# Will this change to a Trainium2 kernel pass its check?

The kernel runs 3 model parts in a row (beit, qwen317, starcoder3) on the 8 cores of one Trainium2 chip. It is written with Tile and Bass and kept as a source tree under src/, which a build step joins into one file. The check builds it, runs it in the instruction-level simulator with the race detector on, and compares the outputs with a reference. The source before the change passes.

## The change

~~~diff
--- a/src/common/mlp.py
+++ b/src/common/mlp.py
@@ -1,15 +1,39 @@
 from src.common import exchange, stream
 from src.common.kit import ACT, BF
 CHUNKS, CHUNK = 3, 256
-SEMS = ("m_u", "m_s", "m_h", "m_d", "m_ed", "m_ea", "p_sent")
+SEMS = ("m_o", "m_u", "m_s", "m_h", "m_t", "m_e", "m_d", "m_ed", "m_ea", "p_sent")
 REMOTE = ("p_in0", "p_in1", "p_in2", "p_in3")
 ROWS = [("m_hid", (128, 2, 6, 128), BF), ("m_silu", (128, 2, CHUNK), BF)]
-def free(k, engine, M, u):
-    if u % CHUNKS == 0 and M.first:
-        engine.wait_ge(k.sem["m_d"], M.before * (u // CHUNKS + 1))
-def down_pe(k, M, a):
+FIRST_BANK = 2
+def order_dve(k, M, a):
+    nc, s = k.nc.vector, k.sem
+    nc.wait_ge(s[f"{M.arrived}{a}"], exchange.LANDED)
+    if M.half and a:
+        nc.wait_ge(s["p_sent"], M.sent)
+    for g in range(M.tiles // 4):
+        out = k.sb(f"{M.input}{a}")[:, 4 * g : 4 * g + 4, :].rearrange("p j (r q) -> p r j q", q=16)
+        src = k.sb(M.gathered)[:, a, :, 64 * g : 64 * g + 64].rearrange("p r (j q) -> p r j q", q=16)
+        nc.tensor_copy(out, src).then_inc(s["m_o"], 1)
+def ordered(k, M, a, j):
+    if j % 4 == 0:
+        k.nc.tensor.wait_ge(k.sem["m_o"], M.order + M.tiles // 4 * a + j // 4 + 1)
+def turn_pe(k, M, u):
+    nc, s, n, a = k.nc.tensor, k.sem, M.unit + u, u // CHUNKS
+    nc.wait_ge(s["m_h"], n + 1)
+    nc.wait_ge(s["m_e"], n)
+    if u % CHUNKS == 0:
+        nc.wait_ge(s["m_ed"], (M.first + M.chunks * a) // 2)
+    for m in range(2):
+        t = nc.transpose(k.bank_bf(4)[:, m * 128 : (m + 1) * 128], k.sb("m_tok")[:, n % 2, m * 128 : (m + 1) * 128], k.sb("ident")[:])
+    t.then_inc(s["m_t"], 1)
+def turn_dve(k, M, u):
+    nc, s, n, a, c = k.nc.vector, k.sem, M.unit + u, u // CHUNKS, u % CHUNKS
+    nc.wait_ge(s["m_t"], n + 1)
+    if c == 0 and M.half:
+        nc.wait_ge(s["m_d"], M.before * (a + 1))
+    nc.tensor_copy(k.sb("m_hid")[:, a, 2 * c : 2 * c + 2, :], k.bank_bf(4)[:, 0:CHUNK].rearrange("p (m t) -> p m t", m=2)).then_inc(s["m_e"], 1)
+def down_pe(k, M, a, last_turn):
     nc, s = k.nc.tensor, k.sem
-    nc.wait_ge(s["m_h"], M.unit + CHUNKS * (a + 1))
     for c in range(M.chunks):
         n = M.first + M.chunks * a + c
         if c >= 4:
@@ -18,9 +42,15 @@
             nc.wait_ge(s["m_ed"], n // 2)
             nc.wait_ge(s["m_ea"], n // 2)
         for m in range(6):
-            if a == 0 and c == 0:
+            if c == 0 and a == 0:
                 stream.landed(k, nc, M.down_load + m)
-            mm = nc.matmul(k.bank(4 + c % 4), k.sb("m_hid")[:, a, m, :], k.sb(M.down)[:, m, c * 512 : (c + 1) * 512], start=m == 0, stop=m == 5)
+            if c == 0 and m == 0:
+                nc.wait_ge(s["m_e"], M.unit + CHUNKS * a + 2)
+            if c == 0 and m == 4:
+                last_turn()
+                nc.wait_ge(s["m_e"], M.unit + CHUNKS * (a + 1))
+            bank = FIRST_BANK if c == 0 else 4 + c % 4
+            mm = nc.matmul(k.bank(bank), k.sb("m_hid")[:, a, m, :], k.sb(M.down)[:, m, c * 512 : (c + 1) * 512], start=m == 0, stop=m == 5)
         mm.then_inc(s["m_d"], 1)
 def down_dve(k, M, a):
     empty(k, k.nc.vector, M, a, 0)
@@ -32,7 +62,7 @@
         engine.wait_ge(s["p_sent"], M.sent)
     for c in range(odd, M.chunks, 2):
         engine.wait_ge(s["m_d"], M.first + M.chunks * a + c + 1)
-        out, ps = k.sb(M.part)[:, a, c * 512 : (c + 1) * 512], k.bank(4 + c % 4)
+        out, ps = k.sb(M.part)[:, a, c * 512 : (c + 1) * 512], k.bank(4 + c % 4 if c else FIRST_BANK)
         if odd:
             engine.activation(out, ps, ACT.Copy).then_inc(s["m_ea"], 1)
         else:
--- a/src/main.py
+++ b/src/main.py
@@ -50,13 +50,13 @@
         k.sem = sems.take(tc, LOCAL, REMOTE)
         used = [n for n in plan.tensors if n not in (*second.FIRST_USED, *third.FIRST_USED, *fourth.FIRST_USED)]
         end1, end2, end3, end4, end5 = (k.sem[f"end{n}"] for n in (1, 2, 3, 4, 5))
-        rank = nc.partition_id([mybir.EngineType.SP, mybir.EngineType.Activation])
         with tc.tile_critical(name="attention", done={(end1, 1): k.memory(used)}):
             first.sp(k)
             first.pe(k)
             first.act(k)
             first.dve(k)
             first.pool(k)
+        rank = nc.partition_id([mybir.EngineType.SP, mybir.EngineType.Activation])
         with tc.tile_critical(name="hidden", done={(end2, 1): k.memory(second.USED), (end2, 2): [k.y0_all[:, :], k.y1_all[:, :]]}):
             second.sp(k)
             second.pe(k)
--- a/src/qwen/mlp.py
+++ b/src/qwen/mlp.py
@@ -1,9 +1,10 @@
-from src.common import exchange, stream
+from src.common import stream
 from src.common.kit import ACT, MUL
-from src.common.mlp import CHUNK, CHUNKS
+from src.common.mlp import CHUNK, CHUNKS, ordered
 from src.qwen import load
 from src.qwen.config import FT
 class M:
+    arrived, gathered, input, tiles, order = "h2_in", "q_h2_all", "q_hx", FT, 0
     down, down_load, part, recv = "q_wdown", load.WDOWN, "q_part", "q_recv"
     unit, half, first, chunks, sent = 0, 0, 0, 4, 32
 def up_pe(k, u):
@@ -11,14 +12,12 @@
     if a == 0:
         stream.landed(k, nc, load.GATE_UP[2 * c])
         stream.landed(k, nc, load.GATE_UP[2 * c + 1])
-    if c == 0:
-        nc.wait_ge(s[f"h2_in{a}"], exchange.LANDED)
     if u >= 2:
         nc.wait_ge(s["m_h"], u - 1)
-    for n in range(4):
-        for j in range(FT):
-            w = k.sb("q_wgu")[:, c, n // 2, j, n % 2 * 128 : n % 2 * 128 + 128]
-            mm = nc.matmul(k.bank(u % 2)[:, n * 128 : (n + 1) * 128], w, k.sb("q_h2_all")[:, a, :, j * 16 : (j + 1) * 16], start=j == 0, stop=j == FT - 1)
+    for j in range(FT):
+        ordered(k, M, a, j)
+        ps = k.bank(u % 2).rearrange("p (n c) -> p n c", n=2)
+        mm = nc.matmul(ps, k.sb(f"q_hx{a}")[:, j, :], k.sb("q_wgu")[:, c, :, j, :], start=j == 0, stop=j == FT - 1)
     mm.then_inc(s["m_u"], 1)
 def up_act(k, u):
     nc, s = k.nc.scalar, k.sem
@@ -27,8 +26,9 @@
         nc.wait_ge(s["m_h"], u - 1)
     nc.activation(k.sb("m_silu")[:, u % 2, :], k.bank(u % 2)[:, 0:CHUNK], ACT.Silu).then_inc(s["m_s"], 1)
 def up_dve(k, u):
-    nc, s, a, c = k.nc.vector, k.sem, u // CHUNKS, u % CHUNKS
+    nc, s = k.nc.vector, k.sem
     nc.wait_ge(s["m_s"], u + 1)
-    out = k.sb("m_hid")[:, a, 2 * c : 2 * c + 2, :].rearrange("p m t -> p (m t)")
-    nc.tensor_tensor(out, k.bank(u % 2)[:, CHUNK : 2 * CHUNK], k.sb("m_silu")[:, u % 2, :], MUL).then_inc(s["m_h"], 1)
+    if u >= 2:
+        nc.wait_ge(s["m_t"], u - 1)
+    nc.tensor_tensor(k.sb("m_tok")[:, u % 2, :], k.bank(u % 2)[:, CHUNK : 2 * CHUNK], k.sb("m_silu")[:, u % 2, :], MUL).then_inc(s["m_h"], 1)
 
--- a/src/qwen/plan.py
+++ b/src/qwen/plan.py
@@ -18,10 +18,12 @@
     recv2, _ = stack(W2, ("q_recv", (128, 2, 2048), BF))
     wide, _ = stack(ACTS, ("q_h_all", (128, 2, 8, 256), BF), ("q_h2_all", (128, 2, 8, 256), BF))
     turned = stack(ACTS + 8_192, ("q_hT0", (128, 16, 128), BF))[0] + stack(ACTS + 30_720, ("q_hT1", (128, 16, 128), BF))[0]
+    inputs, _ = stack(ACTS + 28_672, ("q_hx0", (128, 16, 128), BF), ("q_hx1", (128, 16, 128), BF))
+    tok, _ = stack(TAIL + 64, ("m_tok", (128, 2, 256), BF))
     part, _ = stack(ACTS, ("q_part", (128, 2, 2048), BF))
     acts, end = stack(ACTS + 40_960, ("q_x1T", (128, 2, 256), F32), ("q_h2T", (128, 2, 256), BF), ("q_y1T", (128, 2, 384), BF), ("q_y1", (128, 2, 256), BF),
                       *mlp.ROWS, ("r_sq", (128, 2, 256), F32), ("r_g", (128, 2, 384), F32), ("r_tok", (128, 2, 64), F32), ("r_rs", (128, 2, 16), F32),
                       ("s_mom", (128, 2, 48), F32), ("s_h", (128, 2, 384), BF))
     assert end <= ACTS + 58_880, end - ACTS
-    return weights + early + attn + attn2 + attn3 + attn4 + recv + recv2 + wide + turned + part + acts
+    return weights + early + attn + attn2 + attn3 + attn4 + recv + recv2 + wide + turned + inputs + tok + part + acts
 
--- a/src/sections/second.py
+++ b/src/sections/second.py
@@ -5,26 +5,33 @@
 from src.star import mlp as s_mlp
 from src.star import norm as s_norm
 Q, S = q_mlp.M, s_mlp.M
-FIRST_USED = ("q_recv", "q_y1T", "q_y1", "m_hid", "m_silu", "s_mom", "s_t", "s_h", "s_h_all", "s_wup", "s_wdown", "s_bd", "s_res", "s_part", "s_recv", "s_xa", "s_xb", "s_xr")
-USED = (*FIRST_USED, "b_y0", "ident", "pick", "ones32", "twos32", "eps5", "eps6", "warm", "vecs2", "q_h2_all", "q_wgu", "q_wdown", "q_part", "q_x1T",
+FIRST_USED = ("q_hx0", "q_hx1", "m_tok", "s_hx0", "s_hx1", "s_bup", "q_recv", "q_y1T", "q_y1", "m_hid", "m_silu", "s_mom", "s_t", "s_h", "s_h_all", "s_wup", "s_wdown", "s_bd", "s_res", "s_part", "s_recv", "s_xa", "s_xb", "s_xr")
+USED = (*FIRST_USED, "b_y0", "ident", "pick", "ones", "ones32", "twos32", "eps5", "eps6", "warm", "vecs2", "q_h2_all", "q_wgu", "q_wdown", "q_part", "q_x1T",
         "r_sq", "r_g", "r_tok", "r_rs")
 def pe(k):
-    for u in (0, 1, 2):
-        q_mlp.up_pe(k, u)
-    mlp.down_pe(k, Q, 0)
+    q_mlp.up_pe(k, 0)
+    q_mlp.up_pe(k, 1)
+    mlp.turn_pe(k, Q, 0)
+    q_mlp.up_pe(k, 2)
+    mlp.turn_pe(k, Q, 1)
+    mlp.down_pe(k, Q, 0, lambda: mlp.turn_pe(k, Q, 2))
     q_mlp.up_pe(k, 3)
     s_norm.sum_pe(k, 0)
     q_mlp.up_pe(k, 4)
     s_norm.total_pe(k, 0)
+    mlp.turn_pe(k, Q, 3)
     q_mlp.up_pe(k, 5)
-    mlp.down_pe(k, Q, 1)
+    mlp.turn_pe(k, Q, 4)
+    mlp.down_pe(k, Q, 1, lambda: mlp.turn_pe(k, Q, 5))
+    s_mlp.up_pe(k, 0)
     s_norm.rows_pe(k, 0)
-    s_mlp.up_pe(k, 0)
     s_mlp.up_pe(k, 1)
     s_norm.sum_pe(k, 1)
+    mlp.turn_pe(k, S, 0)
     s_mlp.up_pe(k, 2)
     s_norm.total_pe(k, 1)
-    mlp.down_pe(k, S, 0)
+    mlp.turn_pe(k, S, 1)
+    mlp.down_pe(k, S, 0, lambda: mlp.turn_pe(k, S, 2))
     s_norm.rows_pe(k, 1)
 def act(k):
     k.warm("Silu", 3)
@@ -49,21 +56,35 @@
     mlp.down_act(k, S, 0)
     s_norm.rows_act(k, 1)
 def dve(k):
-    for u in (0, 1, 2):
-        q_mlp.up_dve(k, u)
+    mlp.order_dve(k, Q, 0)
+    q_mlp.up_dve(k, 0)
+    mlp.order_dve(k, Q, 1)
+    q_mlp.up_dve(k, 1)
+    mlp.turn_dve(k, Q, 0)
+    q_mlp.up_dve(k, 2)
+    mlp.turn_dve(k, Q, 1)
+    mlp.turn_dve(k, Q, 2)
     mlp.down_dve(k, Q, 0)
     q_mlp.up_dve(k, 3)
     s_norm.out_dve(k, 0)
     q_mlp.up_dve(k, 4)
+    mlp.turn_dve(k, Q, 3)
     s_norm.moments_dve(k, 0)
     s_norm.norm_dve(k, 0)
+    q_mlp.up_dve(k, 5)
+    mlp.turn_dve(k, Q, 4)
+    mlp.turn_dve(k, Q, 5)
     s_norm.order_dve(k, 0)
-    q_mlp.up_dve(k, 5)
+    mlp.order_dve(k, S, 0)
     mlp.down_dve(k, Q, 1)
     s_norm.out_dve(k, 1)
+    mlp.turn_dve(k, S, 0)
     s_norm.moments_dve(k, 1)
     s_norm.norm_dve(k, 1)
+    mlp.turn_dve(k, S, 1)
+    mlp.turn_dve(k, S, 2)
     s_norm.order_dve(k, 1)
+    mlp.order_dve(k, S, 1)
     mlp.down_dve(k, S, 0)
 def pool(k):
     b_tail.rows_pool(k)
--- a/src/sections/third.py
+++ b/src/sections/third.py
@@ -2,19 +2,24 @@
 from src.star import mlp as s_mlp
 S = s_mlp.M
 FIRST_USED = ("s_y2", "y2_sb0")
-USED = ("spread", "vecs2", "m_hid", "s_h_all", "s_wup", "s_wdown", "s_part", "s_recv", "s_res", *FIRST_USED)
+USED = ("spread", "ident", "ones", "m_hid", "m_tok", "s_hx1", "s_bup", "s_wup", "s_wdown", "s_part", "s_recv", "s_res", *FIRST_USED)
 def pe(k):
     s_mlp.up_pe(k, 3)
     s_mlp.up_pe(k, 4)
+    mlp.turn_pe(k, S, 3)
     s_mlp.sum_pe(k, 0)
     s_mlp.up_pe(k, 5)
-    mlp.down_pe(k, S, 1)
+    mlp.turn_pe(k, S, 4)
+    mlp.down_pe(k, S, 1, lambda: mlp.turn_pe(k, S, 5))
 def act(k):
     for u in (3, 4, 5):
         s_mlp.up_act(k, u)
     mlp.down_act(k, S, 1)
 def dve(k):
+    mlp.turn_dve(k, S, 3)
     s_mlp.rows_dve(k, 0)
+    mlp.turn_dve(k, S, 4)
+    mlp.turn_dve(k, S, 5)
     mlp.down_dve(k, S, 1)
 def pool(k):
     s_mlp.rows_pool(k, 0)
--- a/src/star/load.py
+++ b/src/star/load.py
@@ -3,7 +3,8 @@
 from src.qwen.load import END as QWEN_END
 WUP = QWEN_END
 LATE = WUP + CHUNKS
-BDOWN = LATE + 1
+BUP = LATE + 1
+BDOWN = BUP + 1
 WDOWN = BDOWN + 1
 END = WDOWN + 2 * CHUNKS
 LAST = 23
@@ -13,10 +14,11 @@
         at = slice(c * CHUNK, (c + 1) * CHUNK)
         out.append((k.sb("s_wup")[:, 0:LAST, at], up[:, 0:LAST, at], (("u_m", 4), ("h2_in0", 16))))
     out.append((k.sb("s_wup")[:, LAST, :], up[:, LAST, :], (("x_p", 3),)))
+    out.append((k.sb("s_bup")[0:1, :], k.ins["starcoder3_b_up"][:].unsqueeze(0), (("m_o", 8),)))
     bias = k.ins["starcoder3_b_down"][:].rearrange("(j c) -> j c", j=8)
     out.append((k.sb("s_bd")[:], bias.unsqueeze(1).to_broadcast([8, 16, 384]), None))
     down = rows(k, "starcoder3_w_down")
-    windows = (("m_u", 4), ("p_in0", 16)), (("m_u", 5), ("h3_in0", 16)), (("m_u", 6), ("p_in1", 16))
+    windows = (("m_u", 4), ("p_in0", 16)), (("m_u", 5),), (("m_u", 6), ("p_in1", 16))
     for m in range(2 * CHUNKS):
         out.append((k.sb("s_wdown")[:, m, :], down[:, m, :], windows[m // 2]))
     assert len(out) == END - WUP
--- a/src/star/mlp.py
+++ b/src/star/mlp.py
@@ -1,13 +1,13 @@
-from src.common import exchange, mlp, stream
-from src.common.consts import column
+from src.common import exchange, stream
 from src.common.kit import ACT, ADD
-from src.common.mlp import CHUNK, CHUNKS
+from src.common.mlp import CHUNK, CHUNKS, ordered
 from src.star import load
 from src.star.config import FT
 SEMS = ("z_b", "z_p", "z_y")
 REMOTE = ("y2_in0", "y2_in1")
 BLOCK = 384
 class M:
+    arrived, gathered, input, tiles, order = "h3_in", "s_h_all", "s_hx", FT, 8
     down, down_load, part, recv = "s_wdown", load.WDOWN, "s_part", "s_recv"
     unit, half, first, chunks, sent = 6, 2, 8, 6, 64
     before = 4
@@ -16,21 +16,20 @@
     if a == 0:
         stream.landed(k, nc, load.WUP + c)
         stream.landed(k, nc, load.LATE)
-    if c == 0:
-        nc.wait_ge(s[f"h3_in{a}"], exchange.LANDED)
+    if u == 0:
+        stream.landed(k, nc, load.BUP)
     nc.wait_ge(s["m_h"], n - 1)
-    for m in range(2):
-        for j in range(FT):
-            w = k.sb("s_wup")[:, j, c * CHUNK + m * 128 : c * CHUNK + m * 128 + 128]
-            mm = nc.matmul(k.bank(n % 2)[:, m * 128 : (m + 1) * 128], w, k.sb("s_h_all")[:, a, :, j * 16 : (j + 1) * 16], start=j == 0, stop=j == FT - 1)
+    ps = k.bank(n % 2)[:, 0:CHUNK]
+    nc.matmul(ps, k.sb("ones")[0:1, :], k.sb("s_bup")[0:1, c * CHUNK : (c + 1) * CHUNK], start=True, stop=False)
+    for j in range(FT):
+        ordered(k, M, a, j)
+        mm = nc.matmul(ps, k.sb(f"s_hx{a}")[:, j, :], k.sb("s_wup")[:, j, c * CHUNK : (c + 1) * CHUNK], start=False, stop=j == FT - 1)
     mm.then_inc(s["m_u"], 1)
 def up_act(k, u):
-    nc, s, a, c, n = k.nc.scalar, k.sem, u // CHUNKS, u % CHUNKS, M.unit + u
-    mlp.free(k, nc, M, u)
+    nc, s, n = k.nc.scalar, k.sem, M.unit + u
     nc.wait_ge(s["m_u"], n + 1)
-    for m in (2 * c, 2 * c + 1):
-        op = nc.activation(k.sb("m_hid")[:, a, m, :], k.bank(n % 2)[:, m % 2 * 128 : m % 2 * 128 + 128], ACT.Gelu_apprx_tanh, bias=column(k, "starcoder3_b_up", m))
-    op.then_inc(s["m_h"], 1)
+    nc.wait_ge(s["m_t"], n - 1)
+    nc.activation(k.sb("m_tok")[:, n % 2, :], k.bank(n % 2)[:, 0:CHUNK], ACT.Gelu_apprx_tanh).then_inc(s["m_h"], 1)
 def bias_pool(k, a):
     nc, s = k.nc.gpsimd, k.sem
     stream.landed(k, nc, load.BDOWN)
@@ -39,7 +38,7 @@
 def sum_pe(k, a):
     nc, s, recv = k.nc.tensor, k.sem, k.sb("s_recv")[:, a, :]
     nc.wait_ge(s[f"p_in{2 + a}"], exchange.LANDED)
-    nc.wait_ge(*((s["z_y"], 1) if a else (s["f_d"], 12)))
+    nc.wait_ge(*((s["z_y"], 1) if a else (s["f_rows"], 4)))
     for j in range(8):
         sel = k.sb("spread")[:, 112 - 16 * j : 240 - 16 * j]
         mm = nc.matmul(k.bank(3)[:, 0:BLOCK], sel, recv[:, j * BLOCK : (j + 1) * BLOCK], start=j == 0, stop=j == 7)
--- a/src/star/norm.py
+++ b/src/star/norm.py
@@ -9,7 +9,7 @@
 def sum_pe(k, a):
     nc, s = k.nc.tensor, k.sem
     nc.wait_ge(s[f"p_in{a}"], exchange.LANDED)
-    nc.wait_ge(*((s["f_d"], 4) if a else (s["root"], ROOT_STAR)))
+    nc.wait_ge(*((s["f_rows"], 2) if a else (s["root"], ROOT_STAR)))
     rows.add_up(k, k.bank(3), k.sb("q_recv")[:, a, :], WRAP).then_inc(s["f_p"], 1)
 def out_dve(k, a):
     nc, s, y1 = k.nc.vector, k.sem, k.sb("q_y1T")[:, a, 0:256]
@@ -34,7 +34,7 @@
     nc.wait_ge(s["f_x"], 2 * a + 1)
     nc.tensor_copy(k.sb("s_xb")[:].rearrange("p (t j q) -> p t j q", t=3, q=16), y1.rearrange("p (j t q) -> p t j q", t=3, q=16)).then_inc(s["f_x"], 1)
 def rows_pe(k, a):
-    nc, s, ps = k.nc.tensor, k.sem, k.bank_bf(2)
+    nc, s, ps = k.nc.tensor, k.sem, k.bank_bf(3)
     nc.wait_ge(s["f_x"], 2 * a + 2)
     for n in range(5):
         src = k.sb("s_xa")[:, n * 128 : (n + 1) * 128] if n < 2 else k.sb("s_xb")[:, (n - 2) * 128 : (n - 1) * 128]
@@ -48,8 +48,8 @@
 def rows_act(k, a):
     nc, s = k.nc.scalar, k.sem
     nc.wait_ge(s["f_p"], 3 * a + 3)
-    nc.activation(k.sb("q_y1")[:, a, :], k.bank_bf(2)[:, 0:ROWS], ACT.Copy).then_inc(s["f_rows"], 1)
-    nc.activation(k.sb("s_xr")[:, a, :], k.bank_bf(2)[:, ROWS : ROWS + RES], ACT.Copy).then_inc(s["f_rows"], 1)
+    nc.activation(k.sb("q_y1")[:, a, :], k.bank_bf(3)[:, 0:ROWS], ACT.Copy).then_inc(s["f_rows"], 1)
+    nc.activation(k.sb("s_xr")[:, a, :], k.bank_bf(3)[:, ROWS : ROWS + RES], ACT.Copy).then_inc(s["f_rows"], 1)
 def rows_pool(k, a):
     k.nc.gpsimd.wait_ge(k.sem["f_rows"], 2 * a + 1)
     def place(rank):
--- a/src/star/plan.py
+++ b/src/star/plan.py
@@ -12,5 +12,6 @@
     assert end <= ACTS
     wide, end = stack(ACTS + 16_384, ("s_h_all", (128, 2, 8, 384), BF), ("s_part", (128, 2, 3072), BF))
     assert end == ACTS + 40_960
-    return up + recv + down + outs + wide
+    inputs = stack(ACTS + 8_192, ("s_hx0", (128, 24, 128), BF), ("s_bup", (1, 768), BF))[0] + stack(ACTS, ("s_hx1", (128, 24, 128), BF))[0]
+    return up + recv + down + outs + wide + inputs
 
~~~

## Review

The change adds tiles q_hx0, q_hx1, m_tok, s_hx0, s_hx1 and s_bup and new semaphores. At which offsets do the tiles of the qwen part lie, and which of them share bytes with the new q_hx and m_tok?

~~~text
$ cat -n src/qwen/plan.py | sed -n '1,26p'
1	from src.common import mlp
2	from src.common.arena import stack
3	from src.common.kit import BF, F32
4	from src.common.layout import ACTS, TAIL, W1, W2
5	def plan():
6	    weights, end = stack(W2, ("q_wqkv", (128, 16, 512), BF), ("q_wo", (128, 2, 2048), BF), ("q_wgu", (128, 3, 2, 16, 256), BF), ("q_wdown", (128, 6, 2048), BF))
7	    assert end == ACTS
8	    early, end = stack(TAIL, ("q_ss", (16, 2), F32), ("q_ss_all", (128, 2), F32), ("q_cs", (128, 2, 2, 64), BF), ("q_gn", (128, 2, 128), BF))
9	    attn, end = stack(ACTS + 20_480, ("q_un", (128, 2, 512), F32), ("q_rope", (128, 4, 3, 64), F32), ("q_qk", (128, 2, 3, 128), BF), ("q_qkT", (128, 2, 3, 128), BF))
10	    assert end == ACTS + 30_720
11	    attn2, end = stack(ACTS + 34_816, ("q_junk", (128, 3, 128), BF), ("q_v", (128, 2, 128), BF), ("q_p", (128, 2, 2, 256), BF), ("q_pT", (128, 2, 4, 128), BF),
12	                       ("q_small", (128, 64), F32))
13	    assert end <= ACTS + 40_960
14	    attn3, end = stack(ACTS + 45_568, ("b_hg", (128, 2, 256), BF), ("q_mixT", (128, 2, 2, 128), BF))
15	    attn4, end = stack(ACTS + 49_152, ("q_tab", (128, 2, 4, 3, 64), F32))
16	    recv, end = stack(W1 + 35_328, ("q_recv_o", (128, 2, 2048), BF))
17	    assert end == W2
18	    recv2, _ = stack(W2, ("q_recv", (128, 2, 2048), BF))
19	    wide, _ = stack(ACTS, ("q_h_all", (128, 2, 8, 256), BF), ("q_h2_all", (128, 2, 8, 256), BF))
20	    turned = stack(ACTS + 8_192, ("q_hT0", (128, 16, 128), BF))[0] + stack(ACTS + 30_720, ("q_hT1", (128, 16, 128), BF))[0]
21	    part, _ = stack(ACTS, ("q_part", (128, 2, 2048), BF))
22	    acts, end = stack(ACTS + 40_960, ("q_x1T", (128, 2, 256), F32), ("q_h2T", (128, 2, 256), BF), ("q_y1T", (128, 2, 384), BF), ("q_y1", (128, 2, 256), BF),
23	                      *mlp.ROWS, ("r_sq", (128, 2, 256), F32), ("r_g", (128, 2, 384), F32), ("r_tok", (128, 2, 64), F32), ("r_rs", (128, 2, 16), F32),
24	                      ("s_mom", (128, 2, 48), F32), ("s_h", (128, 2, 384), BF))
25	    assert end <= ACTS + 58_880, end - ACTS
26	    return weights + early + attn + attn2 + attn3 + attn4 + recv + recv2 + wide + turned + part + acts
~~~

In the star part of the placement, at which offsets do s_wup, s_recv, s_wdown, s_h_all and s_part lie beside the new s_hx0, s_hx1 and s_bup?

~~~text
$ cat -n src/star/plan.py | sed -n '1,15p'
1	from src.common.arena import stack
2	from src.common.kit import BF, F32
3	from src.common.layout import ACTS, W1, W2
4	def plan():
5	    up, end = stack(W1, ("s_wup", (128, 24, 768), BF), ("s_bd", (128, 384), BF), ("s_res", (128, 2, 384), F32),
6	                    ("s_xa", (128, 256), BF), ("s_xb", (128, 384), BF), ("s_xr", (128, 2, 384), BF))
7	    assert end <= W2
8	    recv, end = stack(W2 + 8_192, ("s_recv", (128, 2, 3072), BF), ("s_y2", (128, 2, 384), BF), ("s_t", (128, 2, 256), F32))
9	    assert end <= W2 + 24_576
10	    down, _ = stack(W2 + 24_576, ("s_wdown", (128, 6, 3072), BF))
11	    outs, end = stack(W2 + 73_728, ("y2_sb0", (128, 8, 384), BF), ("y2_sb1", (128, 8, 384), BF))
12	    assert end <= ACTS
13	    wide, end = stack(ACTS + 16_384, ("s_h_all", (128, 2, 8, 384), BF), ("s_part", (128, 2, 3072), BF))
14	    assert end == ACTS + 40_960
15	    return up + recv + down + outs + wide
~~~

Both plans import stack from src/common/arena.py. How does stack advance the offset?

~~~text
$ cat -n src/common/arena.py | sed -n '1,24p'
1	from concourse import mybir
2	from src.common.kit import F32
3	SIZE = 212_832
4	def nbytes(shape, dtype):
5	    n = mybir.dt.size(dtype)
6	    for d in shape[1:]:
7	        n *= d
8	    return n
9	class Arena:
10	    def __init__(self, nc, slab, base, psum):
11	        self.nc, self.slab, self.base, self.psum, self.tensors = nc, slab, base, psum, {}
12	    def place(self, plan):
13	        for name, shape, dtype, offset in plan:
14	            assert offset % 32 == 0 and offset + nbytes(shape, dtype) <= SIZE, (name, offset, nbytes(shape, dtype))
15	            assert name not in self.tensors, name
16	            self.tensors[name] = self.nc.alloc_sbuf_tensor_at(name, list(shape), dtype, offset=self.base + offset)
17	def stack(offset, *rows):
18	    plan = []
19	    for name, shape, dtype in rows:
20	        plan.append((name, shape, dtype, offset))
21	        offset += -(-nbytes(shape, dtype) // 32) * 32
22	    return plan, offset
23	def psum_tensor(nc):
24	    return nc.alloc_psum_tensor("psum_all", [128, 8 * 512], F32)
~~~

Stack rounds to 32 bytes: q_hx0 and q_hx1 (4096 bytes each) would fill ACTS+28672 to 36864, inside s_part; s_hx0 lies inside q_h2_all at ACTS+8192; s_hx1 at ACTS lies inside q_part and q_h_all; m_tok lies on q_cs and q_gn. Hazards opened: these shared bytes, the m_o, m_e and m_t counts, and banks 2 to 4. What does the shared exchange of partial sums wait for?

~~~text
$ cat -n src/common/mlp.py | sed -n '1,44p'
1	from src.common import exchange, stream
2	from src.common.kit import ACT, BF
3	CHUNKS, CHUNK = 3, 256
4	SEMS = ("m_u", "m_s", "m_h", "m_d", "m_ed", "m_ea", "p_sent")
5	REMOTE = ("p_in0", "p_in1", "p_in2", "p_in3")
6	ROWS = [("m_hid", (128, 2, 6, 128), BF), ("m_silu", (128, 2, CHUNK), BF)]
7	def free(k, engine, M, u):
8	    if u % CHUNKS == 0 and M.first:
9	        engine.wait_ge(k.sem["m_d"], M.before * (u // CHUNKS + 1))
10	def down_pe(k, M, a):
11	    nc, s = k.nc.tensor, k.sem
12	    nc.wait_ge(s["m_h"], M.unit + CHUNKS * (a + 1))
13	    for c in range(M.chunks):
14	        n = M.first + M.chunks * a + c
15	        if c >= 4:
16	            nc.wait_ge(s["m_ea" if c % 2 else "m_ed"], (n - 4) // 2 + 1)
17	        elif c == 0 and n:
18	            nc.wait_ge(s["m_ed"], n // 2)
19	            nc.wait_ge(s["m_ea"], n // 2)
20	        for m in range(6):
21	            if a == 0 and c == 0:
22	                stream.landed(k, nc, M.down_load + m)
23	            mm = nc.matmul(k.bank(4 + c % 4), k.sb("m_hid")[:, a, m, :], k.sb(M.down)[:, m, c * 512 : (c + 1) * 512], start=m == 0, stop=m == 5)
24	        mm.then_inc(s["m_d"], 1)
25	def down_dve(k, M, a):
26	    empty(k, k.nc.vector, M, a, 0)
27	def down_act(k, M, a):
28	    empty(k, k.nc.scalar, M, a, 1)
29	def empty(k, engine, M, a, odd):
30	    s = k.sem
31	    if M.sent:
32	        engine.wait_ge(s["p_sent"], M.sent)
33	    for c in range(odd, M.chunks, 2):
34	        engine.wait_ge(s["m_d"], M.first + M.chunks * a + c + 1)
35	        out, ps = k.sb(M.part)[:, a, c * 512 : (c + 1) * 512], k.bank(4 + c % 4)
36	        if odd:
37	            engine.activation(out, ps, ACT.Copy).then_inc(s["m_ea"], 1)
38	        else:
39	            engine.tensor_copy(out, ps).then_inc(s["m_ed"], 1)
40	def down_pool(k, M, a):
41	    nc, s, n = k.nc.gpsimd, k.sem, M.first + M.chunks * (a + 1)
42	    nc.wait_ge(s["m_ed"], n // 2)
43	    nc.wait_ge(s["m_ea"], n // 2)
44	    exchange.scatter(k, k.sb(M.recv)[:, a, :], k.sb(M.part)[:, a, :], "R (S q) c -> S (R q) c", f"p_in{M.half + a}", "p_sent")
~~~

The same hazards need the order on each engine; the change rewrites the engine lists. What stands ahead of and behind each new step on PE, Activation, Vector and Pool in the second section?

~~~text
$ cat -n src/sections/second.py | sed -n '1,80p'
1	from src.beit import tail as b_tail
2	from src.common import exchange, mlp, stream
3	from src.qwen import mlp as q_mlp
4	from src.star import load as s_load
5	from src.star import mlp as s_mlp
6	from src.star import norm as s_norm
7	Q, S = q_mlp.M, s_mlp.M
8	FIRST_USED = ("q_recv", "q_y1T", "q_y1", "m_hid", "m_silu", "s_mom", "s_t", "s_h", "s_h_all", "s_wup", "s_wdown", "s_bd", "s_res", "s_part", "s_recv", "s_xa", "s_xb", "s_xr")
9	USED = (*FIRST_USED, "b_y0", "ident", "pick", "ones32", "twos32", "eps5", "eps6", "warm", "vecs2", "q_h2_all", "q_wgu", "q_wdown", "q_part", "q_x1T",
10	        "r_sq", "r_g", "r_tok", "r_rs")
11	def pe(k):
12	    for u in (0, 1, 2):
13	        q_mlp.up_pe(k, u)
14	    mlp.down_pe(k, Q, 0)
15	    q_mlp.up_pe(k, 3)
16	    s_norm.sum_pe(k, 0)
17	    q_mlp.up_pe(k, 4)
18	    s_norm.total_pe(k, 0)
19	    q_mlp.up_pe(k, 5)
20	    mlp.down_pe(k, Q, 1)
21	    s_norm.rows_pe(k, 0)
22	    s_mlp.up_pe(k, 0)
23	    s_mlp.up_pe(k, 1)
24	    s_norm.sum_pe(k, 1)
25	    s_mlp.up_pe(k, 2)
26	    s_norm.total_pe(k, 1)
27	    mlp.down_pe(k, S, 0)
28	    s_norm.rows_pe(k, 1)
29	def act(k):
30	    k.warm("Silu", 3)
31	    for u in (0, 1, 2):
32	        q_mlp.up_act(k, u)
33	    mlp.down_act(k, Q, 0)
34	    q_mlp.up_act(k, 3)
35	    s_norm.out_act(k, 0)
36	    q_mlp.up_act(k, 4)
37	    s_norm.root_act(k, 0)
38	    k.warm("Silu", 6)
39	    q_mlp.up_act(k, 5)
40	    mlp.down_act(k, Q, 1)
41	    s_norm.rows_act(k, 0)
42	    k.warm("Gelu_apprx_tanh", 4)
43	    for u in (0, 1):
44	        s_mlp.up_act(k, u)
45	    s_norm.out_act(k, 1)
46	    s_mlp.up_act(k, 2)
47	    s_norm.root_act(k, 1)
48	    k.warm("Gelu_apprx_tanh", 5)
49	    mlp.down_act(k, S, 0)
50	    s_norm.rows_act(k, 1)
51	def dve(k):
52	    for u in (0, 1, 2):
53	        q_mlp.up_dve(k, u)
54	    mlp.down_dve(k, Q, 0)
55	    q_mlp.up_dve(k, 3)
56	    s_norm.out_dve(k, 0)
57	    q_mlp.up_dve(k, 4)
58	    s_norm.moments_dve(k, 0)
59	    s_norm.norm_dve(k, 0)
60	    s_norm.order_dve(k, 0)
61	    q_mlp.up_dve(k, 5)
62	    mlp.down_dve(k, Q, 1)
63	    s_norm.out_dve(k, 1)
64	    s_norm.moments_dve(k, 1)
65	    s_norm.norm_dve(k, 1)
66	    s_norm.order_dve(k, 1)
67	    mlp.down_dve(k, S, 0)
68	def pool(k):
69	    b_tail.rows_pool(k)
70	    mlp.down_pool(k, Q, 0)
71	    s_norm.norm_pool(k, 0)
72	    mlp.down_pool(k, Q, 1)
73	    s_norm.rows_pool(k, 0)
74	    s_mlp.bias_pool(k, 0)
75	    s_norm.norm_pool(k, 1)
76	    mlp.down_pool(k, S, 0)
77	    s_norm.rows_pool(k, 1)
78	    s_mlp.bias_pool(k, 1)
79	def sp(k):
80	    sp = k.nc.sync
~~~

The star norm moves its rows from bank 2 to bank 3 and replaces f_d by f_rows in one wait. Which steps read and write bank 3 and bank 2 in this file, and what increments f_d, f_p, f_x and f_rows?

~~~text
$ cat -n src/star/norm.py | sed -n '1,80p'
1	from src.common import exchange, rows
2	from src.common.consts import column
3	from src.common.counts import ROOT_STAR, STAT_STAR
4	from src.common.kit import ACT, ADD, FREE, MUL, SUB
5	from src.star.config import D, FT, WRAP
6	SEMS = ("f_p", "f_d", "f_sq", "f_x", "f_rows")
7	REMOTE = ("h3_in0", "h3_in1", "y1_in")
8	ROWS, RES = 256, 384
9	def sum_pe(k, a):
10	    nc, s = k.nc.tensor, k.sem
11	    nc.wait_ge(s[f"p_in{a}"], exchange.LANDED)
12	    nc.wait_ge(*((s["f_d"], 4) if a else (s["root"], ROOT_STAR)))
13	    rows.add_up(k, k.bank(3), k.sb("q_recv")[:, a, :], WRAP).then_inc(s["f_p"], 1)
14	def out_dve(k, a):
15	    nc, s, y1 = k.nc.vector, k.sem, k.sb("q_y1T")[:, a, 0:256]
16	    nc.wait_ge(s["f_p"], 3 * a + 1)
17	    nc.tensor_tensor(y1, k.bank(3)[:, 0:256], k.sb("q_x1T")[:, a, :], ADD).then_inc(s["f_d"], 1)
18	    nc.wait_ge(s["f_d"], 8 * a + 1)
19	    tok = k.sb("r_tok")[:, a, :].rearrange("p (h s q) -> p s h q", h=2, q=16)
20	    halves = y1.rearrange("p (h n q) -> p h q n", h=2, q=16)
21	    nc.tensor_reduce(tok[:, 0, :, :], halves, axis=FREE, op=ADD)
22	    nc.wait_ge(s["f_sq"], a + 1)
23	    nc.tensor_reduce(tok[:, 1, :, :], k.sb("r_sq")[:, a, :].rearrange("p (h n q) -> p h q n", h=2, q=16), axis=FREE, op=ADD).then_inc(s["stat"], 1)
24	def out_act(k, a):
25	    nc, s = k.nc.scalar, k.sem
26	    nc.wait_ge(s["f_d"], 8 * a + 1)
27	    nc.activation(k.sb("r_sq")[:, a, :], k.sb("q_y1T")[:, a, 0:256], ACT.Square).then_inc(s["f_sq"], 1)
28	def order_dve(k, a):
29	    nc, s, y1 = k.nc.vector, k.sem, k.sb("q_y1T")[:, a, :]
30	    nc.tensor_copy(y1[:, 256:384], y1[:, 0:128]).then_inc(s["f_x"], 1)
31	    if a:
32	        nc.wait_ge(s["f_rows"], 2)
33	    nc.tensor_copy(k.sb("s_xa")[:].rearrange("p (t j q) -> p t j q", t=2, q=16), y1[:, 0:256].rearrange("p (j t q) -> p t j q", t=2, q=16))
34	    nc.wait_ge(s["f_x"], 2 * a + 1)
35	    nc.tensor_copy(k.sb("s_xb")[:].rearrange("p (t j q) -> p t j q", t=3, q=16), y1.rearrange("p (j t q) -> p t j q", t=3, q=16)).then_inc(s["f_x"], 1)
36	def rows_pe(k, a):
37	    nc, s, ps = k.nc.tensor, k.sem, k.bank_bf(2)
38	    nc.wait_ge(s["f_x"], 2 * a + 2)
39	    for n in range(5):
40	        src = k.sb("s_xa")[:, n * 128 : (n + 1) * 128] if n < 2 else k.sb("s_xb")[:, (n - 2) * 128 : (n - 1) * 128]
41	        t = nc.transpose(ps[:, n * 128 : (n + 1) * 128], src, k.sb("ident")[:])
42	    t.then_inc(s["f_p"], 1)
43	def total_pe(k, a):
44	    nc, s, tok = k.nc.tensor, k.sem, k.sb("r_tok")[:, a, :]
45	    nc.wait_ge(s["stat"], STAT_STAR + a + 1)
46	    nc.matmul(k.bank(3)[:, 256:288], k.sb("twos32")[:].to_broadcast([128, 128]), tok[:, 0:32], start=True, stop=False)
47	    nc.matmul(k.bank(3)[:, 256:288], k.sb("ones32")[:].to_broadcast([128, 128]), tok[:, 32:64], start=False, stop=True).then_inc(s["f_p"], 1)
48	def rows_act(k, a):
49	    nc, s = k.nc.scalar, k.sem
50	    nc.wait_ge(s["f_p"], 3 * a + 3)
51	    nc.activation(k.sb("q_y1")[:, a, :], k.bank_bf(2)[:, 0:ROWS], ACT.Copy).then_inc(s["f_rows"], 1)
52	    nc.activation(k.sb("s_xr")[:, a, :], k.bank_bf(2)[:, ROWS : ROWS + RES], ACT.Copy).then_inc(s["f_rows"], 1)
53	def rows_pool(k, a):
54	    k.nc.gpsimd.wait_ge(k.sem["f_rows"], 2 * a + 1)
55	    def place(rank):
56	        return k.y1_all[a * 128 + 16 * rank : a * 128 + 16 * rank + 16, :].rearrange("q (j c) -> j q c", j=8)
57	    exchange.to_first(k, [(place, k.sb("q_y1")[:, a, :])], "y1_in")
58	def moments_dve(k, a):
59	    nc, s, ps = k.nc.vector, k.sem, k.bank(3)
60	    mean, sq, var = (k.sb("s_mom")[:, a, n * 16 : (n + 1) * 16] for n in range(3))
61	    nc.wait_ge(s["f_p"], 3 * a + 2)
62	    nc.tensor_scalar(mean, ps[:, 256:272], 1.0 / D, 0.0, MUL, ADD).then_inc(s["f_d"], 1)
63	    nc.wait_ge(s["f_d"], 8 * a + 2)
64	    nc.tensor_tensor(sq, mean, mean, MUL).then_inc(s["f_d"], 1)
65	    nc.wait_ge(s["f_d"], 8 * a + 3)
66	    nc.scalar_tensor_tensor(var, ps[:, 272:288], 1.0 / D, sq, MUL, SUB).then_inc(s["f_d"], 1)
67	def root_act(k, a):
68	    nc, s = k.nc.scalar, k.sem
69	    nc.wait_ge(s["f_d"], 8 * a + 4)
70	    nc.activation(k.sb("r_rs")[:, a, :], k.sb("s_mom")[:, a, 32:48], ACT.Sqrt, bias=k.sb("eps5")[:]).then_inc(s["root"], 1)
71	def norm_dve(k, a):
72	    nc, s, rs, y1 = k.nc.vector, k.sem, k.sb("r_rs")[:, a, :], k.sb("q_y1T")[:, a, 0:256]
73	    t, g, h = k.sb("s_t")[:, a, :], k.sb("r_g")[:, a, :], k.sb("s_h")[:, a, :]
74	    nc.tensor_tensor(rows.tiles(t), rows.tiles(y1), rows.each_tile(k.sb("s_mom")[:, a, 0:16], WRAP), SUB).then_inc(s["f_d"], 1)
75	    nc.wait_ge(s["root"], ROOT_STAR + a + 1)
76	    nc.reciprocal(rs, rs).then_inc(s["flip"], 1)
77	    nc.wait_ge(s["flip"], ROOT_STAR + a + 1)
78	    nc.wait_ge(s["f_d"], 8 * a + 5)
79	    nc.tensor_tensor(rows.tiles(t), rows.tiles(t), rows.each_tile(rs, WRAP), MUL).then_inc(s["f_d"], 1)
80	    nc.wait_ge(s["f_d"], 8 * a + 6)
~~~

The load list gains an entry with the wait m_o at 8 and loses the h3_in0 wait. Which waits does each load carry in the old list, and in what order do they stand?

~~~text
$ cat -n src/star/load.py | sed -n '1,23p'
1	from src.beit.load import rows
2	from src.common.mlp import CHUNK, CHUNKS
3	from src.qwen.load import END as QWEN_END
4	WUP = QWEN_END
5	LATE = WUP + CHUNKS
6	BDOWN = LATE + 1
7	WDOWN = BDOWN + 1
8	END = WDOWN + 2 * CHUNKS
9	LAST = 23
10	def loads(k):
11	    out, up = [], rows(k, "starcoder3_w_up")
12	    for c in range(CHUNKS):
13	        at = slice(c * CHUNK, (c + 1) * CHUNK)
14	        out.append((k.sb("s_wup")[:, 0:LAST, at], up[:, 0:LAST, at], (("u_m", 4), ("h2_in0", 16))))
15	    out.append((k.sb("s_wup")[:, LAST, :], up[:, LAST, :], (("x_p", 3),)))
16	    bias = k.ins["starcoder3_b_down"][:].rearrange("(j c) -> j c", j=8)
17	    out.append((k.sb("s_bd")[:], bias.unsqueeze(1).to_broadcast([8, 16, 384]), None))
18	    down = rows(k, "starcoder3_w_down")
19	    windows = (("m_u", 4), ("p_in0", 16)), (("m_u", 5), ("h3_in0", 16)), (("m_u", 6), ("p_in1", 16))
20	    for m in range(2 * CHUNKS):
21	        out.append((k.sb("s_wdown")[:, m, :], down[:, m, :], windows[m // 2]))
22	    assert len(out) == END - WUP
23	    return out
~~~

The load entries name a wait list or None. How does src/common/stream.py issue them, in which queue, and what does landed wait for?

~~~text
$ cat -n src/common/stream.py | sed -n '1,15p'
1	from src.common.sems import RING
2	RUN = 512
3	def names():
4	    return [f"ring{n}" for n in range(RING)]
5	def issue(k, loads, first, first_short=1 << 30):
6	    sp = k.nc.sync
7	    for n, (out, src, credit) in enumerate(loads, first):
8	        if n >= RING:
9	            sp.wait_ge(k.sem[f"ring{n % RING}"], 16 * (n // RING))
10	        long = n >= first_short and len(src.shape) == 2 and src.shape[1] > RUN
11	        for name, count in credit or ():
12	            sp.wait_ge(k.sem[name], count)
13	        sp.dma_start(out=out, in_=src, max_dma_last_dim=RUN if long else None).then_inc(k.sem[f"ring{n % RING}"], 16)
14	def landed(k, engine, n):
15	    engine.wait_ge(k.sem[f"ring{n % RING}"], 16 * (n // RING + 1))
~~~

m_o reaches 8 once both input copies of the qwen part are done, and s_bup lies in q_h2_all. q_h2_all, q_cs and q_gn in the first section are open. What stands in the second half of src/sections/first.py, in particular the Vector and Pool lists and the place where end1 is counted?

~~~text
$ cat -n src/sections/first.py | sed -n '76,141p'
76	        q_oproj.rows_act(k, a)
77	def dve(k):
78	    consts.dve(k)
79	    b_ln1.zeros_dve(k)
80	    b_ln1.dve(k)
81	    consts.dve_late(k)
82	    b_load.small_dve(k)
83	    b_attn.dve(k)
84	    b_oproj.dve(k)
85	    for a in range(5):
86	        b_mlp.down_dve(k, a)
87	        if a in (2, 3):
88	            b_tail.reduce_dve(k, a - 2)
89	            b_tail.gain_dve(k, a - 2)
90	    q_qkv.order_dve(k, 0)
91	    q_qkv.order_dve(k, 1)
92	    q_qkv.root_dve(k, 0)
93	    q_qkv.root_dve(k, 1)
94	    q_qkv.rotate_dve(k, 0)
95	    q_attn.turn_dve(k, 0)
96	    q_attn.soft_dve(k, 0)
97	    for a in (2, 3, 4):
98	        b_tail.reduce_dve(k, a)
99	    q_attn.norm_dve(k, 0)
100	    q_attn.weights_dve(k, 0)
101	    q_attn.mix_dve(k, 0)
102	    q_qkv.rotate_dve(k, 1)
103	    q_oproj.empty_dve(k, 0)
104	    q_attn.turn_dve(k, 1)
105	    q_attn.soft_dve(k, 1)
106	    q_attn.norm_dve(k, 1)
107	    q_attn.weights_dve(k, 1)
108	    q_attn.mix_dve(k, 1)
109	    q_oproj.empty_dve(k, 1)
110	    for a in (0, 1):
111	        q_oproj.rows_dve(k, a)
112	        q_oproj.norm_dve(k, a)
113	def pool(k):
114	    consts.pool(k)
115	    b_fold.scale_pool(k)
116	    b_oproj.residual_pool(k)
117	    b_attn.pool(k)
118	    b_oproj.pool(k)
119	    q_load.tables_pool(k)
120	    for a in range(5):
121	        b_mlp.down_pool(k, a)
122	        if a in (2, 3):
123	            b_tail.early_pool(k, a - 2)
124	        if a in (3, 4):
125	            b_tail.square_pool(k, a - 3)
126	    q_qkv.value_pool(k, 0)
127	    q_qkv.value_pool(k, 1)
128	    for a in (0, 1):
129	        q_oproj.empty_pool(k, a)
130	    for a in (0, 1):
131	        q_oproj.norm_pool(k, a)
132	def sp(k):
133	    stream.issue(k, b_load.first_loads(k), 0)
134	    consts.loads(k, k.nc.sync, 1)
135	    consts.loads(k, k.nc.sync, 2)
136	    stream.issue(k, b_load.loads(k, k.nc.sync.partition_id()), b_load.SMALL)
137	    q_load.small_sp(k)
138	    stream.issue(k, q_load.loads(k), b_load.END, b_load.END)
139	    for name, count in (("x_p", 4), ("t_a", 9), ("root", counts.ROOT_QMLP + 2), ("x_d", 6), ("h2_in0", 16)):
140	        k.nc.sync.wait_ge(k.sem[name], count)
141	    k.nc.sync.nop().then_inc(k.sem["end1"], 1)
~~~

The Vector list of the first section ends with q_oproj.rows_dve and norm_dve, and Pool with norm_pool. Where do the h2 sends stand in src/qwen/oproj.py, and what do they wait for?

~~~text
$ cat -n src/qwen/oproj.py | sed -n '1,72p'
1	from src.common import exchange, rows, stream
2	from src.common.consts import column
3	from src.common.counts import ROOT_QMLP, STAT_QMLP
4	from src.common.kit import ACT, ADD, FREE, MUL
5	from src.qwen import load
6	from src.qwen.config import D, FT
7	SEMS = ("x_o", "x_ed", "x_ea", "x_p", "x_d", "x_sq")
8	REMOTE = ("o_in0", "o_in1", "h2_in0", "h2_in1")
9	def pe(k, a, c0=0, c1=4):
10	    nc, s = k.nc.tensor, k.sem
11	    if a == 0 and c0 == 0:
12	        stream.landed(k, nc, load.WO)
13	    nc.wait_ge(s["q_me"], a + 1)
14	    if a:
15	        nc.wait_ge(s["x_ed"], 2)
16	        nc.wait_ge(s["x_ea"], 2)
17	    for c in range(c0, c1):
18	        if a == 0 and c < 2:
19	            nc.wait_ge(s["q_pe"], 1)
20	        for g in range(2):
21	            mm = nc.matmul(k.bank(4 + c), k.sb("q_mixT")[:, a, g, :], k.sb("q_wo")[:, g, c * 512 : (c + 1) * 512], start=g == 0, stop=g == 1)
22	        mm.then_inc(s["x_o"], 1)
23	def empty_dve(k, a):
24	    for c in (0, 2):
25	        k.nc.vector.wait_ge(k.sem["x_o"], 4 * a + c + 1)
26	        k.nc.vector.tensor_copy(k.sb("q_part")[:, a, c * 512 : (c + 1) * 512], k.bank(4 + c)).then_inc(k.sem["x_ed"], 1)
27	def empty_act(k, a):
28	    for c in (1, 3):
29	        k.nc.scalar.wait_ge(k.sem["x_o"], 4 * a + c + 1)
30	        k.nc.scalar.activation(k.sb("q_part")[:, a, c * 512 : (c + 1) * 512], k.bank(4 + c), ACT.Copy).then_inc(k.sem["x_ea"], 1)
31	def empty_pool(k, a):
32	    nc, s = k.nc.gpsimd, k.sem
33	    nc.wait_ge(s["x_ed"], 2 * a + 2)
34	    nc.wait_ge(s["x_ea"], 2 * a + 2)
35	    exchange.scatter(k, k.sb("q_recv_o")[:, a, :], k.sb("q_part")[:, a, :], "R (S q) c -> S (R q) c", f"o_in{a}", "p_sent")
36	def sum_pe(k, a):
37	    nc, s = k.nc.tensor, k.sem
38	    nc.wait_ge(s[f"o_in{a}"], exchange.LANDED)
39	    if a == 0:
40	        nc.wait_ge(s["q_ex"], 4)
41	    else:
42	        nc.wait_ge(s["root"], ROOT_QMLP + 1)
43	    rows.add_up(k, k.bank(3), k.sb("q_recv_o")[:, a, :], FT).then_inc(s["x_p"], 1)
44	def square_pe(k, a):
45	    nc, s = k.nc.tensor, k.sem
46	    nc.wait_ge(s["stat"], STAT_QMLP + a + 1)
47	    nc.matmul(k.bank(3)[:, 256:272], k.sb("ones32")[:].to_broadcast([128, 128]), k.sb("r_tok")[:, a, 0:16], start=True, stop=True).then_inc(s["x_p"], 1)
48	def rows_dve(k, a):
49	    nc, s, x1 = k.nc.vector, k.sem, k.sb("q_x1T")[:, a, :]
50	    nc.wait_ge(s["x_p"], 2 * a + 1)
51	    y0 = k.sb("b_y0T")[:, a, :].unsqueeze(1).to_broadcast([128, 2, 128])
52	    nc.tensor_tensor(x1.rearrange("p (n c) -> p n c", n=2), k.bank(3)[:, 0:256].rearrange("p (n c) -> p n c", n=2), y0, ADD).then_inc(s["x_d"], 1)
53	    nc.wait_ge(s["x_d"], 3 * a + 1)
54	    gain = rows.each_token(column(k, "qwen317_g_m", 0, FT), FT)
55	    nc.tensor_tensor(rows.tiles(k.sb("r_g")[:, a, 0:256]), rows.tiles(x1), gain, MUL).then_inc(s["x_d"], 1)
56	    nc.wait_ge(s["x_sq"], a + 1)
57	    nc.tensor_reduce(k.sb("r_tok")[:, a, 0:16], rows.by_token(k.sb("r_sq")[:, a, :]), axis=FREE, op=ADD).then_inc(s["stat"], 1)
58	def rows_act(k, a):
59	    nc, s = k.nc.scalar, k.sem
60	    nc.wait_ge(s["x_d"], 3 * a + 1)
61	    nc.activation(k.sb("r_sq")[:, a, :], k.sb("q_x1T")[:, a, :], ACT.Square).then_inc(s["x_sq"], 1)
62	    nc.wait_ge(s["x_p"], 2 * a + 2)
63	    nc.activation(k.sb("r_rs")[:, a, :], k.bank(3)[:, 256:272], ACT.Sqrt, bias=k.sb("eps6")[:], scale=1.0 / D).then_inc(s["root"], 1)
64	def norm_dve(k, a):
65	    nc, s, rs = k.nc.vector, k.sem, k.sb("r_rs")[:, a, :]
66	    nc.wait_ge(s["root"], ROOT_QMLP + a + 1)
67	    nc.reciprocal(rs, rs).then_inc(s["flip"], 1)
68	    nc.wait_ge(s["flip"], ROOT_QMLP + a + 1)
69	    nc.tensor_tensor(rows.tiles(k.sb("q_h2T")[:, a, :]), rows.tiles(k.sb("r_g")[:, a, 0:256]), rows.each_tile(rs, FT), MUL).then_inc(s["x_d"], 1)
70	def norm_pool(k, a):
71	    k.nc.gpsimd.wait_ge(k.sem["x_d"], 3 * a + 3)
72	    exchange.spread(k, k.sb("q_h2_all")[:, a, :, :], k.sb("q_h2T")[:, a, :], "R p c -> S p R c", f"h2_in{a}", "sent")
~~~

From which load onward does the sync queue of the second section issue, and what does it wait for before end2?

~~~text
$ cat -n src/sections/second.py | sed -n '79,86p'
79	def sp(k):
80	    sp = k.nc.sync
81	    stream.issue(k, s_load.loads(k), s_load.WUP, s_load.WUP)
82	    for name, count in (("m_ed", 7), ("m_ea", 7), ("f_p", 6)):
83	        sp.wait_ge(k.sem[name], count)
84	    sp.nop().then_inc(k.sem["end2"], 1)
85	    exchange.first_waits(k, sp, {"y0_in": 5, "y1_in": 2})
86	    sp.nop().then_inc(k.sem["end2"], 1)
~~~

SP issues from WUP in list order, so BUP keeps its ring slot, and end2 waits for m_ed 7, m_ea 7 and f_p 6. The sends and their p_sent counts are open: M.sent is 32 and 64, while the order step now waits p_sent for s_hx1. How does exchange count p_sent, LANDED and the first waits?

~~~text
$ cat -n src/common/exchange.py | sed -n '1,27p'
1	from concourse.replica_groups import get_dma_mask_from_physical, logical_to_physical_core_id
2	from src.common.kit import CORES
3	LANDED, SENT = 16, 16
4	ENGINES = (16, 16, 16, 16, 8, 8, 8, 8)
5	FIRST = sum(ENGINES)
6	def spread(k, out, src, pattern, landed, sent, **sizes):
7	    k.nc.gpsimd.remote_dma_broadcast_einops(out, src, k.sem[landed], k.sem[sent], repeat=pattern, sizes=sizes or None)
8	def scatter(k, out, src, pattern, landed, sent, **sizes):
9	    k.nc.gpsimd.remote_dma_broadcast_einops(out, src, k.sem[landed], k.sem[sent], rearrange=pattern, sizes=sizes or None)
10	def to_first(k, sends, landed):
11	    for arm in k.nc.gpsimd.switch_core_id(n=128):
12	        rank = arm.logical % CORES
13	        first = logical_to_physical_core_id(arm.logical - rank, arm.node_id_4)
14	        engines = get_dma_mask_from_physical(arm.pa.phys, first)
15	        assert engines.bit_count() == ENGINES[rank], (arm, rank)
16	        for out, src in sends:
17	            k.nc.gpsimd.remote_dma(out(rank), src, k.sem[landed], k.sem["first_sent"], pid=first % CORES, routing_id=arm.pa.rid, dma_engine_mask=engines)
18	def first_waits(k, engine, landed, sent=0):
19	    for arm in engine.switch_core_id(n=128):
20	        rank = arm.logical % CORES
21	        if sent:
22	            engine.wait_ge(k.sem["first_sent"], sent * ENGINES[rank])
23	        if rank == 0:
24	            for name, count in landed.items():
25	                engine.wait_ge(k.sem[name], count * FIRST)
26	        elif not sent:
27	            engine.nop()
~~~

Two oproj and two mlp scatters of 16 give p_sent 64. No count or cycle was found that fires.

## Verdict

1. The change copies inputs to q_hx and s_hx on Vector, swaps matmul operands, transposes m_tok through bank 4, puts the first down block in bank 2 and rows in bank 3.
2. Memory: s_bup (ACTS+14336) and s_hx0 (ACTS+8192) lie in q_h2_all. s_bup waits m_o 8; s_hx0 follows the copies on Vector behind m_t. s_hx1 lies in q_part and waits p_sent 64, four sends of 16. q_hx lies in s_part, written after m_d 9, behind the qwen steps on PE. m_tok equals q_cs plus q_gn, first-section tiles under end1.
3. s_wdown loses h3_in0; rows 2 and 3 (W2+36864 to 49152) lie in q_wgu blocks 0 and 1, read before m_u 5.
4. Bank 4: turns wait m_e and, per half, m_ed 0, 2, 4 or 7; block 4 follows m_e 9 or 12. Bank 2 waits m_ed. Bank 3: rows wait f_x, the sums whose wait the change replaces wait f_rows 2 or 4.
5. Counts: m_h passes from Vector to Activation only after rows_act, behind order_dve and up_dve(5).
6. Heaviest risk, deadlock: order_dve(S,0) precedes down_dve(Q,1), but h3_in0 needs norm_pool(0), ahead of down_pool(Q,1); down_pe(Q,1) does not need that emptying. rows_pe(0) behind up_pe(S,0) is likewise free of a cycle.
7. Open but light: one-row DMA and one-row matmul, rank move.

Forecast: passes.

## The check

~~~text
tile_stack_beit_qwen317_starcoder3.py: 37 modules, 1734 lines
Relative error of output 0 in the simulator: 3.366e-03
Relative error of output 1 in the simulator: 4.791e-03
Relative error of output 2 in the simulator: 5.373e-03
1 passed
~~~

## What the pass rests on

The check agreed: one test passed with relative errors from 0.0034 to 0.0054. The single bank 4 for all transposes of turn_pe rests on its m_e wait, since for the second turn m_h 2 comes from up_dve(1), which Vector runs ahead of turn_dve(0). What does the check report once this one wait is removed?

The m_e wait in turn_pe keeps PE from writing the next transposes into bank 4 until Vector has copied the previous ones into m_hid. Without it, turn_pe(Q, 1) waits for m_h 2 from up_dve(1), which stands ahead of turn_dve(Q, 0) on Vector, and up_pe(2) adds m_o and m_h 1, also from earlier steps. PE's write and Vector's read of bank 4 are then unordered.

~~~diff
--- a/src/common/mlp.py
+++ b/src/common/mlp.py
@@ -20,7 +20,6 @@
 def turn_pe(k, M, u):
     nc, s, n, a = k.nc.tensor, k.sem, M.unit + u, u // CHUNKS
     nc.wait_ge(s["m_h"], n + 1)
-    nc.wait_ge(s["m_e"], n)
     if u % CHUNKS == 0:
         nc.wait_ge(s["m_ed"], (M.first + M.chunks * a) // 2)
     for m in range(2):
~~~

Data race: the race detector likely stops the run with a RaceCondition or PsumBankConflict on bank 4 between a PE transpose of turn_pe and the Vector copy of turn_dve.

~~~text
tile_stack_beit_qwen317_starcoder3.py: 37 modules, 1733 lines
E   concourse.bass_interp.WorkerRaceCondition: Worker process crashed during simulation: 1 (exit code 1), 4 (exit code 1), 5 (exit code 1), 8 (exit code 1)
E   Worker 1 raised bass_rust.PsumBankConflict: PSUM bank conflict (core 0): PE WRITE(psum_all) and the earlier DVE READ(psum_all) both use PSUM bank 4, partitions 0-31, and nothing orders them: the earlier instruction is DVE instruction #199 and engine PE is only synchronized with DVE instructions through #198. Two engines may not access one 2048-byte PSUM bank within the same 32-partition quadrant at the same time, reads included and whether or not their bytes overlap (here partitions 0-127 on DVE and 0-127 on PE): the bank is one single-ported RAM per partition and the hardware does not arbitrate. On trn2 the NEFF runs to completion and NRT reports TRAINIUM_NC_ERROR_TYPE_PSUM_COLLISION (NRT_EXEC_COMPLETED_WITH_ERR, code 1004), a colliding read can return corrupted data and a colliding Activation or DVE write is mostly dropped; measured for every pairing of a PE write, an Activation read or write and a DVE read or write in one block, clean across quadrants and across banks. Order the two with a semaphore wait, or put them on different banks. (neuron-cc's scheduler fences such pairs
E   Prior Instruction I-2690 : DVE TensorCopy wait:S[m_t]>=1 out=[dt.bfloat16@timed_kernel/m_hid_196_set:[[1536, 128], [1, 256]]] in=[dt.bfloat16@psum_all_set+4096:[[8192, 128], [1, 256]]]  update:S[m_e]++1 layer=timed_kernel
E   Current Instruction I-2262 :  PE Matmult wait:S[m_h]>=2 out=[dt.bfloat16@psum_all_set+4096:[[8192, 128], [1, 128]]] in=[dt.bfloat16@timed_kernel/ident_95_set:[[128, 128], [1, 128]], dt.bfloat16@timed_kernel/m_tok_190_set+256:[[512, 128], [1, 128]]] start_tensor_calc=True stop_tensor_calc=True is_transpose=True tile_size=(128, 128) tile_position=(0, 0)  layer=timed_kernel
E   Prior READ AP: PhysicalAccessPattern(ap=[[8192, 128], [1, 256]], offset=4096, dtype=dt.bfloat16, dynamic_ap_info=None, memref='psum_all', memsetref='psum_all_set', shape_register=None, bass_ap=None)
E   Current WRITE AP: PhysicalAccessPattern(ap=[[8192, 128], [1, 128]], offset=4096, dtype=dt.bfloat16, dynamic_ap_info=None, memref='psum_all', memsetref='psum_all_set', shape_register=None, bass_ap=None)
E   Prior Instruction Traceback:
E     File "test_sim_stack_beit_qwen317_starcoder3.py", line 1161, in test_tile_stack_beit_qwen317_starcoder3
E       _rtest()
E     File "test_sim_stack_beit_qwen317_starcoder3.py", line 867, in test_tile_stack_beit_qwen317_starcoder3
E       _ret = tile_stack_beit_qwen317_starcoder3_kernel(tc, ins, outs)
E     File "src/main.py:64, in tile_stack_beit_qwen317_starcoder3_kernel
E       sections_second__dve(k)
E     File "src/sections/second.py:63, in sections_second__dve
E       common_mlp__turn_dve(k, sections_second__Q, 0)
E     File "src/common/mlp.py:33, in common_mlp__turn_dve
E       nc.tensor_copy(k.sb("m_hid")[:, a, 2 * c : 2 * c + 2, :], k.bank_bf(4)[:, 0:common_mlp__CHUNK].rearrange("p (m t) -> p m t", m=2)).then_inc(s["m_e"], 1)
E   Current Instruction Traceback:
E     File "test_sim_stack_beit_qwen317_starcoder3.py", line 1161, in test_tile_stack_beit_qwen317_starcoder3
E       _rtest()
E     File "test_sim_stack_beit_qwen317_starcoder3.py", line 867, in test_tile_stack_beit_qwen317_starcoder3
E       _ret = tile_stack_beit_qwen317_starcoder3_kernel(tc, ins, outs)
E     File "src/main.py:62, in tile_stack_beit_qwen317_starcoder3_kernel
E       sections_second__pe(k)
E     File "src/sections/second.py:16, in sections_second__pe
E       common_mlp__turn_pe(k, sections_second__Q, 1)
E     File "src/common/mlp.py:26, in common_mlp__turn_pe
E       t = nc.transpose(k.bank_bf(4)[:, m * 128 : (m + 1) * 128], k.sb("m_tok")[:, n % 2, m * 128 : (m + 1) * 128], k.sb("ident")[:])
E   (The other workers' errors are in this exception's `raised`, and on stderr.)
1 failed
~~~

## Why

In src/common/mlp.py every turn_pe writes its transposes into PSUM bank 4 on PE, and turn_dve copies them into m_hid on Vector and increments m_e. The m_e wait in turn_pe orders each new pair of transposes behind the previous copy.

With that wait removed, worker 1 raised PsumBankConflict on bank 4: turn_pe(Q, 1) had waited for m_h at 2, but that count comes from up_dve(1), which Vector issues before turn_dve(Q, 0). With the wait, the check passed. The runs isolate this wait alone; the m_o, m_t, m_ed and p_sent waits, the s_bup placement and the moved rank were not tested separately.

In these runs, writing bank 4 again held when PE had first waited for a count reached no earlier than the copy that read it, and failed when the remaining waits reached only earlier Vector steps.

Read before the verdict: src/qwen/plan.py:1-26, src/star/plan.py:1-15, src/common/arena.py:1-24, src/common/mlp.py:1-44, src/sections/second.py:1-80, src/star/norm.py:1-80, src/star/load.py:1-23, src/common/stream.py:1-15, src/sections/first.py:76-141, src/qwen/oproj.py:1-72, src/sections/second.py:79-86, src/common/exchange.py:1-27.
